# Will this change to a Trainium2 kernel pass its check?

The kernel runs 3 model parts in a row (bertl, mixerl, mpt1b) on the 8 cores of one Trainium2 chip. It is written with Tile and Bass and kept as a source tree under src/, which a build step joins into one file. The check builds it, runs it in the instruction-level simulator with the race detector on, and compares the outputs with a reference. The source before the change passes.

## The change

~~~diff
--- a/src/bertl/attention.py
+++ b/src/bertl/attention.py
@@ -1,55 +1,48 @@
+from itertools import chain
 from src.bertl import inproj, probs, scores
 from src.common.order import run, weave
 from src.common.section import Section
-def _uses(k, s, names, pairs):
-    names = names + [n for n in sorted(k.used, key=str) if isinstance(n, str)]
-    pairs = sorted({*pairs, *(n for n in k.used if not isinstance(n, str))})
-    k.used.clear()
-    for line in (s.pe, s.act, s.dve, s.pool):
-        if line.n:
-            s.ends(line.last(), *(k.a[n] for n in names), *(k.a.pairs[i] for i in pairs))
-def columns_early(k):
+def columns(k):
     nc, a, s = k.nc, k.a, k.s
     out = a.bank(7)[:, :22]
     s.dve.wait(s.pe.mark(nc.tensor.matmul(out, lhsT=a["vecs0"][:], rhs=a["ident"][:22, :22], start=True, stop=True)))
     k.free[7] = s.dve.mark(nc.vector.tensor_copy(out=a["cols0"][:], in_=out))
     s.act.wait(k.free[7])
-QK = ["q0", "q1", "kk", "k0", "k1"]
-def head0(k):
-    with Section(k, "head0") as s:
-        for j in range(3):
-            inproj.flip_tile(k, j)
-        columns_early(k)
-        run(inproj.queries_keys(k, 0, 0))
-        for j in range(3, 5):
-            inproj.flip_tile(k, j)
-        run(inproj.queries_keys(k, 0, 320))
-        _uses(k, s, [f"x{j}" for j in range(5)] + ["xT0", "ident", "wq", "wk", "cols0", "vecs0", "q0", "kk"], range(4))
-def head1(k):
-    with Section(k, "head1") as s:
-        scores.split(k, 0)
-        other = scores.both(k, 0, ((0, 4), (4, 1)))
-        for j in range(5, 8):
-            inproj.flip_tile(k, j, dve=False)
-            run(other, 2)
-        weave(inproj.queries_keys(k, 1, 0), other, 2)
-        for j in range(8, 10):
-            inproj.flip_tile(k, j, dve=False)
-            run(other, 2)
-        weave(inproj.queries_keys(k, 1, 320), other, 2)
-        scores.split(k, 1)
-        run(other)
-        other = scores.both(k, 1, ((0, 1), (1, 4)))
-        for b in range(2):
-            weave(inproj.values(k, b), other, 2)
-        run(other)
-        names = [f"x{j}" for j in range(5, 10)] + ["xT0", "xT1", "ident", "wq", "wk", "wv", "cols0", "v", "bv", "nm", "part"]
-        _uses(k, s, names + QK, range(4))
-def mix(k, chunk):
-    if k.mixing is None:
-        k.mixing = probs.pipeline(k)
-    with Section(k, f"mix{chunk}") as s:
-        while next(k.mixing) < chunk:
+def project(k):
+    flips = lambda tiles, dve: chain(*(inproj.flip_tile(k, j, dve) for j in tiles))
+    run(flips(range(3), True))
+    columns(k)
+    run(inproj.queries_keys(k, 0, 0, dve=True))
+    run(flips((3, 4), True))
+    run(inproj.queries_keys(k, 0, 320, dve=True))
+    other = scores.both(k, 0, ((0, 4), (4, 1)))
+    weave(flips((5, 6, 7), False), other)
+    weave(inproj.queries_keys(k, 1, 0), other)
+    weave(flips((8, 9), False), other)
+    run(other)
+    scores.rows(k)
+    last = inproj.queries_keys(k, 1, 320)
+    run(last, 3)
+    scores.rows(k)
+    run(last)
+    other = scores.both(k, 1, ((0, 1), (1, 4)))
+    weave(inproj.values(k, 0), other)
+    scores.rows(k)
+    weave(inproj.values(k, 1), other, 2)
+    run(other)
+    scores.rows(k)
+def attention(k):
+    a = k.a
+    with Section(k, "attention") as s:
+        project(k)
+        steps = probs.pipeline(k)
+        while next(steps) < 2:
             pass
-        _uses(k, s, [], [])
+        s.ends(s.dve.last(), a["mixA"])
+        run(steps)
+        names = [f"x{j}" for j in range(10)] + [f"p{i}" for i in range(4)]
+        names += ["xT0", "xT1", "ident", "wq", "wk", "wv", "vecs0", "cols0", "q0", "q1", "k0", "k1", "v", "bv", "nm", "part", "ls", "rec"]
+        for line in (s.pe, s.act, s.dve):
+            s.ends(line.last(), *(a[n] for n in names), *a.pairs)
+        s.ends(s.dve.last(), a["mixB"])
 
--- a/src/bertl/inproj.py
+++ b/src/bertl/inproj.py
@@ -21,21 +21,35 @@
             s.act.wait(full)
             k.free[i] = s.act.mark(nc.scalar.copy(out=dst, in_=src))
         k.xt_ready[j].append(k.free[i])
+        yield
 def turn(k):
     k.turns += 1
     return 4 + k.turns % 2
-def queries_keys(k, b, c0):
+def queries_keys(k, b, c0, dve=False):
     nc, a, s = k.nc, k.a, k.s
-    for w, bias, out in (("wq", "b_q", "q0"), ("wk", "b_k", "kk")):
+    cols = slice(b * 640 + c0, b * 640 + c0 + 320)
+    for w, bias, out in (("wq", "b_q", "q"), ("wk", "b_k", "k")):
         i = turn(k)
         bank = a.bank(i)[:, :320]
         s.pe.wait(k.free[i], *(m for j in range(5 if c0 else 3) for m in k.xt_ready[5 * b + j]))
         for n in range(8):
             mm = nc.tensor.matmul(bank, lhsT=a[w][:, n, :], rhs=a[f"xT{b}"][:, n, c0 : c0 + 320], start=n == 0, stop=n == 7)
-        s.act.wait(s.pe.mark(mm))
-        col = a["cols0"][:, COL[bias] : COL[bias] + 1]
-        k.free[i] = s.act.mark(nc.scalar.activation(out=a[out][:, b * 640 + c0 : b * 640 + c0 + 320], in_=bank, func=ACT.Identity, bias=col))
-        k.qk_ready[b] = k.free[i]
+            if n in (2, 5):
+                yield
+        full = s.pe.mark(mm)
+        for h in range(2):
+            hp = slice(64 * h, 64 * h + 64)
+            col = a["cols0"][hp, COL[bias] : COL[bias] + 1]
+            line = s.dve if h and dve else s.act
+            line.wait(full)
+            if h and dve:
+                inst = nc.vector.tensor_scalar(out=a[out + "1"][hp, cols], in0=bank[hp], scalar1=col, scalar2=None, op0=ALU.add)
+            else:
+                inst = nc.scalar.activation(out=a[f"{out}{h}"][hp, cols], in_=bank[hp], func=ACT.Identity, bias=col)
+            k.qk_ready[b, h] = line.mark(inst)
+        if dve:
+            s.pe.wait(k.qk_ready[b, 0])
+        k.free[i] = k.qk_ready[b, 1]
         yield
 def values(k, b):
     nc, a, s = k.nc, k.a, k.s
--- a/src/bertl/plan.py
+++ b/src/bertl/plan.py
@@ -26,9 +26,8 @@
     "wv": (154112, (128, 8, 128), BF, 0, 0),
     "q0": (156160, (128, 1280), BF, 0, 1),
     "q1": (158720, (128, 1280), BF, 0, 1),
-    "kk": (161280, (128, 1280), BF, 0, 1),
-    "k0": (163840, (128, 1280), BF, 0, 1),
-    "k1": (166400, (128, 1280), BF, 0, 1),
+    "k0": (161280, (128, 1280), BF, 0, 1),
+    "k1": (163840, (128, 1280), BF, 0, 1),
     "v": (168960, (128, 10, 256), BF, 0, 1),
     "nm": (174080, (128, 10, 128), BF, 0, 1),
     "mixA": (176640, (128, 8, 96), BF, 0, 1),
--- a/src/bertl/probs.py
+++ b/src/bertl/probs.py
@@ -15,7 +15,6 @@
     s.act.wait(s.pe.mark(mm), k.p_free[slot])
     e = s.act.mark(nc.scalar.activation(out=a[f"p{slot}"][:, :, :w], in_=a.pairs[i][:, :, :w], func=ACT.Exp, scale=0.125))
     k.free[2 * i] = k.free[2 * i + 1] = e
-    k.used |= {f"p{slot}", i, "q0", "q1", "k0", "k1"}
     return e, slot
 def add(k, c, r, e, slot):
     nc, a, s = k.nc, k.a, k.s
@@ -26,17 +25,21 @@
         lhsT = a["v"][:, 5 * b + r, 128 * h : 128 * h + 128]
         mm = nc.tensor.matmul(a.bank(bank + h)[:, :w], lhsT=lhsT, rhs=a[f"p{slot}"][:, h, :w], start=r == 0, stop=r == 4)
     k.p_free[slot] = k.summed = s.pe.mark(mm)
-    k.used |= {f"p{slot}", bank // 2, "v"}
 def divide(k, c):
     nc, a, s = k.nc, k.a, k.s
     _, _, n, group, m0, _ = CHUNKS[c]
     w, bank = n * 128, 4 + 2 * (c % 2)
-    b0, b1, ls, rec = a.bank(bank)[:, :w], a.bank(bank + 1)[:, :w], a["ls"][:64, :w], a["rec"][:, :w]
+    b0, b1, ls, rec = a.bank(bank)[:, :w], a.bank(bank + 1)[:, :w], a["ls"][:, :w], a["rec"][:, :w]
     s.act.wait(k.summed, k.rec_free)
-    s.act.wait(s.act.mark(nc.scalar.activation(out=ls, in_=b0[64:128], func=ACT.Ln)))
-    e = s.act.mark(nc.scalar.activation(out=rec[0:64], in_=ls, func=ACT.Exp, scale=-1.0))
+    m = s.act.mark(nc.scalar.activation(out=ls[0:64], in_=b0[64:128], func=ACT.Ln))
     s.dve.wait(k.summed, k.rec_free)
-    m = s.dve.mark(nc.vector.reciprocal(out=rec[64:128], in_=b1[0:64]))
+    if c < 2:
+        s.act.wait(m)
+        e = s.act.mark(nc.scalar.activation(out=rec[0:64], in_=ls[0:64], func=ACT.Exp, scale=-1.0))
+        m = s.dve.mark(nc.vector.reciprocal(out=rec[64:128], in_=b1[0:64]))
+    else:
+        s.act.wait(s.act.mark(nc.scalar.activation(out=ls[64:128], in_=b1[0:64], func=ACT.Ln)))
+        m = e = s.act.mark(nc.scalar.activation(out=rec, in_=ls, func=ACT.Exp, scale=-1.0))
     view = "p (j s q) -> p j s q"
     out = a["mix" + group][:].rearrange("p s (j q) -> p j s q", q=16)[:, m0 : m0 + n]
     for h, src, wait in ((1, b1, m), (0, b0, e)):
@@ -44,7 +47,6 @@
         s.dve.wait(wait)
         i0, i1 = (x[hp].rearrange(view, s=8, q=16) for x in (src, rec))
         k.free[bank + h] = k.rec_free = s.dve.mark(nc.vector.tensor_tensor(out=out[hp], in0=i0, in1=i1, op=ALU.mult))
-    k.used |= {bank // 2, "ls", "rec", "mix" + group}
 def pipeline(k):
     steps = [(c, r) for c in range(len(CHUNKS)) for r in range(5)]
     made, due, done = [], {}, -1
--- a/src/bertl/scores.py
+++ b/src/bertl/scores.py
@@ -1,22 +1,17 @@
+from src.bertl.inproj import turn
 from src.common.ctx import ALU, AX
-def split(k, b):
-    a, g, s = k.a, k.nc.gpsimd, k.s
-    c = slice(b * 640, (b + 1) * 640)
-    s.pool.wait(k.qk_ready[b])
-    for out, src in ((a["k0"][0:64, c], a["kk"][0:64, c]), (a["k1"][64:128, c], a["kk"][64:128, c]), (a["q1"][:, c], a["q0"][:, c])):
-        k.split_ready[b] = s.pool.mark(g.tensor_copy(out=out, in_=src))
-        s.pool.wait(k.split_ready[b])
 def maxima(k, b, i0, n):
-    nc, a = k.nc, k.a
+    nc, a, s = k.nc, k.a, k.s
     tiles = slice(5 * b + i0, 5 * b + i0 + n)
     keys = b * 640
     for i in range(n + 1):
         for h in range(2):
-            s, hp, bank = k.s, slice(64 * h, 64 * h + 64), a.bank(6 + h)
-            s.pe.wait(k.free[6 + h], k.qk_ready[b])
+            bank = a.bank(6 + h)
+            s.pe.wait(k.free[6 + h], k.qk_ready[b, h])
             for t in range(n) if i == n else (i,):
-                lhsT = a["q0"][hp, (5 * b + i0 + t) * 128 : (5 * b + i0 + t + 1) * 128]
-                out, rhs = (bank, a["kk"][hp, keys : keys + 512]) if i < n else (bank[:, t * 128 : (t + 1) * 128], a["kk"][hp, keys + 512 : keys + 640])
+                lhsT = a[f"q{h}"][:, (5 * b + i0 + t) * 128 : (5 * b + i0 + t + 1) * 128]
+                kh = a[f"k{h}"]
+                out, rhs = (bank, kh[:, keys : keys + 512]) if i < n else (bank[:, t * 128 : (t + 1) * 128], kh[:, keys + 512 : keys + 640])
                 mm = nc.tensor.matmul(out, lhsT=lhsT, rhs=rhs, start=True, stop=True)
             s.dve.wait(s.pe.mark(mm))
             if i < n:
@@ -25,19 +20,21 @@
                 out, src = a["part"][:, tiles, 1 - h, 1], bank[:, : n * 128].rearrange("p (t r) -> p t r", t=n)
             k.free[6 + h] = s.dve.mark(nc.vector.tensor_reduce(out=out, in_=src, axis=AX.X, op=ALU.max))
             yield
-    s = k.s
     s.dve.wait(k.free[6], k.free[7])
     dst = a["nm"][:, tiles, :].rearrange("p t (h z) -> p t h z", h=2)[:, :, :, 0]
     neg = s.dve.mark(nc.vector.tensor_reduce(out=dst, in_=a["part"][:, tiles], axis=AX.X, op=ALU.max, negate=True))
-    s.pe.wait(neg)
+    k.rows_due.append((b, i0, n, neg))
+def rows(k):
+    nc, a, s = k.nc, k.a, k.s
+    b, i0, n, neg = k.rows_due.pop(0)
+    i = turn(k)
+    s.pe.wait(k.free[i], neg)
     for t in range(n):
-        mm = nc.tensor.matmul(a.bank(6)[:, t * 128 : (t + 1) * 128], lhsT=a["nm"][:, 5 * b + i0 + t, :], rhs=a["ident"][:], start=True, stop=True)
-    s.act.wait(s.pe.mark(mm), k.split_ready[b])
+        mm = nc.tensor.matmul(a.bank(i)[:, t * 128 : (t + 1) * 128], lhsT=a["nm"][:, 5 * b + i0 + t, :], rhs=a["ident"][:], start=True, stop=True)
+    s.act.wait(s.pe.mark(mm))
     cols = slice((5 * b + i0) * 128, (5 * b + i0 + n) * 128)
-    nc.scalar.copy(out=a["q0"][64:65, cols], in_=a.bank(6)[64:65, : n * 128])
-    k.free[6] = s.act.mark(nc.scalar.copy(out=a["q1"][0:1, cols], in_=a.bank(6)[0:1, : n * 128]))
-    k.row_ready[b] = k.free[6]
-    yield
+    nc.scalar.copy(out=a["q0"][64:65, cols], in_=a.bank(i)[64:65, : n * 128])
+    k.free[i] = k.row_ready[b] = s.act.mark(nc.scalar.copy(out=a["q1"][0:1, cols], in_=a.bank(i)[0:1, : n * 128]))
 def both(k, b, parts):
     for i0, n in parts:
         yield from maxima(k, b, i0, n)
--- a/src/common/consts.py
+++ b/src/common/consts.py
@@ -8,8 +8,12 @@
         i = s.pool.mark(nc.gpsimd.affine_select(
             out=a["ident"][:], in_=a["ident"][:], compare_op=ALU.not_equal, fill=1.0, base=0, pattern=[[-1, 128]], channel_multiplier=1,
         ))
-        k0, k1 = a["k0"], a["k1"]
-        for ap, value in ((a["nm"][:], 0.0), (a["v"][:], 1.0), (k0[64:128], 0.0), (k1[0:64], 0.0), (k0[64:65], 1.0), (k1[0:1], 1.0)):
+        q0, q1, k0, k1 = (a[n] for n in ("q0", "q1", "k0", "k1"))
+        s.pool.wait(i)
+        for ap, value in (
+            (q0[64:128], 0.0), (q1[0:64], 0.0), (k0[64:128], 0.0), (k1[0:64], 0.0), (k0[64:65], 1.0), (k1[0:1], 1.0),
+            (a["nm"][:], 0.0), (a["v"][:], 1.0),
+        ):
             zeros = s.pool.mark(nc.gpsimd.memset(ap, value))
             s.pool.wait(zeros)
         nc.vector.memset(a["ones"][:], 1.0)
@@ -23,7 +27,7 @@
             for j in range(tiles):
                 m = s.dve.mark(nc.vector.tensor_copy(out=a[name][:, j, 16 * j : 16 * j + 16], in_=a["s16"][:]))
         s.ends(m, *(a[n] for n in ("ident", "ones", "s16", "selA", "selB")))
-        s.ends(zeros, *(a[n] for n in ("nm", "v", "k0", "k1")))
+        s.ends(zeros, q0, q1, k0, k1, a["nm"], a["v"])
 def columns(k, vecs, cols, bank):
     nc, a = k.nc, k.a
     at = a[vecs].shape[0]
--- a/src/common/ctx.py
+++ b/src/common/ctx.py
@@ -12,7 +12,6 @@
         self.free = [None] * 8
         self.turns = self.pair_turn = self.p_turn = self.unit = 0
         self.p_free = [None] * 4
-        self.used = set()
-        self.xt_ready, self.qk_ready, self.v_ready, self.split_ready, self.row_ready = {}, {}, {}, {}, {}
-        self.mixing = self.summed = self.rec_free = None
+        self.xt_ready, self.qk_ready, self.v_ready, self.row_ready, self.rows_due = {}, {}, {}, {}, []
+        self.summed = self.rec_free = None
 
--- a/src/schedule.py
+++ b/src/schedule.py
@@ -1,4 +1,5 @@
-from src.bertl import attention, rows
+from src.bertl import rows
+from src.bertl.attention import attention
 from src.bertl import config as bertl
 from src.bertl import loads as bertl_loads
 from src.bertl import plan as bertl_plan
@@ -51,13 +52,10 @@
 def first_link(k):
     a = k.a
     with Link(k, "attention", 4, [a[n][:] for n in ("recvA", "recvB", "allxA0", "allxA1")]) as link:
-        attention.head0(k)
-        attention.head1(k)
         rows.residual(k)
         rows.biases(k)
-        attention.mix(k, 2)
+        attention(k)
         link.scatter(a["recvA"][:], a["mixA"][:], "R p S t -> S p R t")
-        attention.mix(k, 3)
         k.nc.scalar.preload_act_table_set("gelu_apprx_tanh_and_others")
         link.scatter(a["recvB"][:], a["mixB"][:], "R p S t -> S p R t")
         rows.out_proj(k, "A")
~~~

## Review

The diff replaces sections head0, head1 and mix by one Section named attention, in src/bertl/attention.py, and relies on s.ends for each tile. Where is Section defined, and which modules open one?

~~~text
$ grep -rnE 'Section|def (ends|wait|mark|last|run|weave|pairs|bank)\b|\.ends\(' src
src/mpt1b/rows.py:3:from src.common.section import Section
src/mpt1b/rows.py:9:    with Section(k, "mpt_norm") as s:
src/mpt1b/rows.py:13:        s.ends(m, x, ln, a["pn"])
src/mpt1b/rows.py:16:    with Section(k, "mpt_flip") as s:
src/mpt1b/rows.py:28:            s.ends(e, a["pnT"], a.pairs[2])
src/mpt1b/rows.py:29:        s.ends(full, a["pn"], a["ident"])
src/mpt1b/rows.py:32:    with Section(k, "mpt_gains") as s:
src/mpt1b/rows.py:40:        s.ends(s.act.last(), a["phT"], a["palln"], a["cols1"])
src/mpt1b/rows.py:41:        s.ends(s.dve.last(), a["phT"], a["palln"], a["cols1"])
src/mpt1b/rows.py:45:    with Section(k, f"finish_p{i}") as s:
src/mpt1b/rows.py:53:        s.ends(full, a["ident"], a["y1"], a["s16"], a[f"prp{i}"])
src/mpt1b/rows.py:54:        s.ends(e, a[f"y2_{i}"], a.pairs[2 + i % 4 // 2])
src/bertl/rows.py:5:from src.common.section import Section
src/bertl/rows.py:9:    with Section(k, "residual") as s:
src/bertl/rows.py:13:        s.ends(m, a["xbA"], a["xbB"], a["xoA"], a["xoB"], a["r_bo"])
src/bertl/rows.py:16:    with Section(k, "biases") as s:
src/bertl/rows.py:18:        s.ends(m, a["r_bab"], a["r_ba"], a["r_bd"])
src/bertl/rows.py:23:    with Section(k, "out_proj" + g) as s:
src/bertl/rows.py:37:        s.ends(full, a["recv" + g], a["wo"])
src/bertl/rows.py:38:        s.ends(m, a.pairs[pair], a["xb" + g], a[sn], a[f"ln{i}"], a["nrm" + g])
src/bertl/rows.py:44:    with Section(k, "flip" + g) as s:
src/bertl/rows.py:47:            s.ends(m, x1T, a.pairs[pair], a["cols0"])
src/bertl/rows.py:48:        s.ends(s.pe.last(), a["nrm" + g], a["ident"])
src/bertl/rows.py:55:    with Section(k, "keep" + g) as s:
src/bertl/rows.py:62:            s.ends(m, a["hi"], a["lo"])
src/bertl/rows.py:63:        s.ends(m, a[sn], a[tn], a[f"ln{i}"], a["r_ga"], a["r_bab"])
src/bertl/rows.py:70:    with Section(k, "add_up" + g) as s:
src/bertl/rows.py:77:        s.ends(m, a.pairs[pair], *(a[src] for _, src in parts))
src/bertl/rows.py:79:            s.ends(m, a["sel" + g])
src/bertl/rows.py:81:            s.ends(m, a["ident"])
src/bertl/rows.py:88:    with Section(k, "second_norm" + g) as s:
src/bertl/rows.py:100:        s.ends(m, a.pairs[pair], ln, a[tn], y0, a["r_gm"], a["r_bm"], *([a[sn]] if g == "B" else []))
src/bertl/attention.py:3:from src.common.section import Section
src/bertl/attention.py:10:            s.ends(line.last(), *(k.a[n] for n in names), *(k.a.pairs[i] for i in pairs))
src/bertl/attention.py:19:    with Section(k, "head0") as s:
src/bertl/attention.py:29:    with Section(k, "head1") as s:
src/bertl/attention.py:51:    with Section(k, f"mix{chunk}") as s:
src/schedule.py:19:def run(tc, ins, outs):
src/common/warm.py:1:from src.common.section import Section
src/common/warm.py:4:    with Section(k, "warm") as s:
(82 lines in all)
~~~

The grep showed Section imported from src/common/section.py and opened in both rows.py files, attention.py and src/common/warm.py; the definitions lay past the printed lines. How does Section.ends attach a tile's release, and which object do wait and mark belong to?

~~~text
$ cat -n src/common/section.py | sed -n '1,80p'
1	class Line:
2	    def __init__(self, section, eng, sem):
3	        self.section, self.eng, self.sem, self.n, self.seen = section, eng, sem, 0, {}
4	    def mark(self, inst):
5	        inst.then_inc(self.sem, 1)
6	        self.n += 1
7	        return self, self.n
8	    def wait(self, *marks):
9	        for m in marks:
10	            if m is not None and m[0].section is self.section and self.seen.get(m[0], 0) < m[1]:
11	                self.eng.wait_ge(m[0].sem, m[1])
12	                self.seen[m[0]] = m[1]
13	    def last(self):
14	        return (self, self.n) if self.n else None
15	class Sems:
16	    def __init__(self, tc):
17	        names = ("pe", "act", "dve", "pool")
18	        self.sets = [{n: tc.alloc_semaphore(f"{n}_{i}") for n in names} for i in range(3)]
19	        self.turn = 0
20	    def take(self):
21	        self.turn += 1
22	        return self.sets[self.turn % len(self.sets)]
23	class Section:
24	    def __init__(self, k, name):
25	        self.k, self.name = k, name
26	    def __enter__(self):
27	        nc, sems = self.k.nc, self.k.sems.take()
28	        self.pe = Line(self, nc.tensor, sems["pe"])
29	        self.act = Line(self, nc.scalar, sems["act"])
30	        self.dve = Line(self, nc.vector, sems["dve"])
31	        self.pool = Line(self, nc.gpsimd, sems["pool"])
32	        self.done = {}
33	        self.k.s = self
34	        self.guard = self.k.tc.tile_critical(name=self.name, done=self.done)
35	        self.guard.__enter__()
36	        return self
37	    def ends(self, mark, *tensors):
38	        if mark[0].section is self:
39	            self.done.setdefault((mark[0].sem, mark[1]), []).extend(t[:] for t in tensors)
40	    def __exit__(self, *exc):
41	        if exc[0] is None:
42	            for line in (self.pe, self.act, self.dve, self.pool):
43	                if line.n:
44	                    self.done.setdefault((line.sem, line.n), [])
45	        return self.guard.__exit__(*exc)
~~~

The same grep showed first_link's neighbour run at line 19 of src/schedule.py, the file whose order the diff changes. In which order are loads, sections, residual, biases, scatters and the warm section emitted there, and which tiles does the Link hold?

~~~text
$ cat -n src/schedule.py | sed -n '1,80p'
1	from src.bertl import attention, rows
2	from src.bertl import config as bertl
3	from src.bertl import loads as bertl_loads
4	from src.bertl import plan as bertl_plan
5	from src.common import consts, mlp, plan, stream
6	from src.common.arena import Arena, plan_of
7	from src.common.ctx import BF, Ctx
8	from src.common.exchange import Link
9	from src.common.section import Sems
10	from src.common.warm import warm
11	from src.mixerl import channels, tokens
12	from src.mixerl import config as mixerl
13	from src.mixerl import loads as mixerl_loads
14	from src.mixerl import plan as mixerl_plan
15	from src.mpt1b import loads as mpt1b_loads
16	from src.mpt1b import plan as mpt1b_plan
17	from src.mpt1b import rows as mpt1b_rows
18	from src.mpt1b.config import LAG, PIECES
19	def run(tc, ins, outs):
20	    k = Ctx(tc, ins, outs)
21	    k.a = Arena(tc.nc, plan_of([plan.PLAN, bertl_plan.PLAN, mixerl_plan.PLAN, mpt1b_plan.PLAN]))
22	    k.sems, k.stream = Sems(tc), stream.Stream(k)
23	    k.every = [tc.nc.dram_tensor(f"every{i}", list(o.shape), BF) for i, o in enumerate(outs[:2])]
24	    k.pieces = [tc.nc.dram_tensor(f"piece{i}", [128, 512], BF) for i in range(len(PIECES))]
25	    with tc.manual_schedule():
26	        tc.nc.scalar.preload_act_table_set("natural_log_exp_and_others")
27	        bertl_loads.head(k)
28	        consts.matrices(k)
29	        warm(k, 12, 3)
30	        k.pid = tc.nc.sync.partition_id()
31	        bertl_loads.own_rows(k)
32	        k.stream.use(stream.BODY)
33	        bertl_loads.rest(k)
34	        bertl_loads.vectors(k, "vecs1", mixerl.VECS)
35	        mixerl_loads.weights(k)
36	        first_link(k)
37	        second_link(k)
38	        third_link(k)
39	        fourth_link(k)
40	def up(k, w, x, hid, m, layer):
41	    cols, col = ("cols0", bertl.COL["b_up"]) if layer == "bertl" else ("cols1", mixerl.COL["b_c0up"])
42	    mlp.up(k, k.a[w], k.a[x], k.a[hid], m, k.a[cols], col)
43	def send_part(k, link, dst, src):
44	    link.scatter(k.a[dst][:], k.a[src][:], "R (S q) n -> S (R q) n", S=8)
45	def rows_out(k, link, i, first, last, src):
46	    dst = k.every[i][128 * first : 128 * last, :].rearrange("(j r q) c -> j r q c", r=8, q=16)
47	    link.gather(dst, src, "R (j q) c -> S j R q c", q=16)
48	def copy_out(k, i, tiles):
49	    for j in tiles:
50	        k.nc.sync.dma_start(out=k.outs[i][128 * j : 128 * j + 128, :], in_=k.every[i][128 * j : 128 * j + 128, :])
51	def first_link(k):
52	    a = k.a
53	    with Link(k, "attention", 4, [a[n][:] for n in ("recvA", "recvB", "allxA0", "allxA1")]) as link:
54	        attention.head0(k)
55	        attention.head1(k)
56	        rows.residual(k)
57	        rows.biases(k)
58	        attention.mix(k, 2)
59	        link.scatter(a["recvA"][:], a["mixA"][:], "R p S t -> S p R t")
60	        attention.mix(k, 3)
61	        k.nc.scalar.preload_act_table_set("gelu_apprx_tanh_and_others")
62	        link.scatter(a["recvB"][:], a["mixB"][:], "R p S t -> S p R t")
63	        rows.out_proj(k, "A")
64	        rows.out_proj(k, "B")
65	        rows.flip(k, "A")
66	        for c in range(2):
67	            link.gather(a[f"allxA{c}"][:], a["x1TA"][:, c], "R p k t -> S p R k t")
68	def second_link(k):
69	    a = k.a
70	    with Link(k, "tokens", 9, [a["allxB"][:], *(a[f"rp{j}"][:] for j in range(6)), a["ht"][:], a["ot"][:]]) as link:
71	        for m in range(4):
72	            up(k, "wu", "allxA0", "hidA0", m, "bertl")
73	        rows.flip(k, "B")
74	        link.gather(a["allxB"][:], a["x1TB"][:], "R p k t -> S p R k t")
75	        consts.columns(k, "vecs1", "cols1", 5)
76	        rows.keep(k, "A")
77	        for j in range(3):
78	            mlp.down(k, a["wd"], a["hidA0"], j, a[f"part{j}"])
79	            send_part(k, link, f"rp{j}", f"part{j}")
80	        for m in range(4):
~~~

Section passes its done map to tc.tile_critical, and the diff of schedule.py puts residual and biases ahead of attention, where the listing from before the change has them after head1; Line.wait skips marks of other sections. The hazards are the early mixA release, semaphore reuse across three sets, PSUM banks in rows, q0 row order, and k.free. Where in the library is tile_critical?

~~~text
$ grep -rnE 'done\b.*(critical|sem)|def tile_critical|critical.*done|done: ' lib/concourse
(library or docs, not printed)
~~~

Section's done map is passed on line 34, and its handling is still unread. For the PSUM hazard of flip_tile, queries_keys and rows, which bank does each code path in src/bertl/inproj.py take, which free mark guards it, and what do values and flip_tile wait on?

~~~text
$ cat -n src/bertl/inproj.py | sed -n '1,70p'
1	from src.bertl.config import COL
2	from src.common.ctx import ACT, ALU
3	def flip_tile(k, j, dve=True):
4	    nc, a, s = k.nc, k.a, k.s
5	    x, out = a[f"x{j}"], a[f"xT{j // 5}"]
6	    c = slice(j % 5 * 128, (j % 5 + 1) * 128)
7	    k.xt_ready[j] = []
8	    for half in range(2):
9	        i = 2 * (j % 2) + half
10	        bank = a.bank(i)
11	        s.pe.wait(k.free[i])
12	        for n in range(4):
13	            f = 4 * half + n
14	            mm = nc.tensor.matmul(bank[:, n * 128 : (n + 1) * 128], lhsT=x[:, f::8], rhs=a["ident"][:], start=True, stop=True)
15	        full = s.pe.mark(mm)
16	        src, dst = bank.rearrange("p (n t) -> p n t", n=4), out[:, 4 * half : 4 * half + 4, c]
17	        if half and dve:
18	            s.dve.wait(full)
19	            k.free[i] = s.dve.mark(nc.vector.tensor_copy(out=dst, in_=src))
20	        else:
21	            s.act.wait(full)
22	            k.free[i] = s.act.mark(nc.scalar.copy(out=dst, in_=src))
23	        k.xt_ready[j].append(k.free[i])
24	def turn(k):
25	    k.turns += 1
26	    return 4 + k.turns % 2
27	def queries_keys(k, b, c0):
28	    nc, a, s = k.nc, k.a, k.s
29	    for w, bias, out in (("wq", "b_q", "q0"), ("wk", "b_k", "kk")):
30	        i = turn(k)
31	        bank = a.bank(i)[:, :320]
32	        s.pe.wait(k.free[i], *(m for j in range(5 if c0 else 3) for m in k.xt_ready[5 * b + j]))
33	        for n in range(8):
34	            mm = nc.tensor.matmul(bank, lhsT=a[w][:, n, :], rhs=a[f"xT{b}"][:, n, c0 : c0 + 320], start=n == 0, stop=n == 7)
35	        s.act.wait(s.pe.mark(mm))
36	        col = a["cols0"][:, COL[bias] : COL[bias] + 1]
37	        k.free[i] = s.act.mark(nc.scalar.activation(out=a[out][:, b * 640 + c0 : b * 640 + c0 + 320], in_=bank, func=ACT.Identity, bias=col))
38	        k.qk_ready[b] = k.free[i]
39	        yield
40	def values(k, b):
41	    nc, a, s = k.nc, k.a, k.s
42	    for t0, n in ((0, 4), (4, 1)):
43	        i = turn(k)
44	        bank = a.bank(i)
45	        s.pe.wait(k.free[i], *(m for j in range(5) for m in k.xt_ready[5 * b + j]))
46	        for t in range(n):
47	            for f in range(8):
48	                lhsT = a[f"xT{b}"][:, f, (t0 + t) * 128 : (t0 + t + 1) * 128]
49	                mm = nc.tensor.matmul(bank[:, t * 128 : (t + 1) * 128], lhsT=lhsT, rhs=a["wv"][:, f, :], start=f == 0, stop=f == 7)
50	            if t < n - 1:
51	                yield
52	        s.dve.wait(s.pe.mark(mm))
53	        src = bank[:, : n * 128].rearrange("p (t h e) -> p t h e", t=n, h=2)
54	        bias = a["bv"][:].rearrange("p (h e) -> p h e", h=2).unsqueeze(1).broadcast_to([128, n, 2, 64])
55	        dst = a["v"][:, 5 * b + t0 : 5 * b + t0 + n, :].rearrange("p t (x e) -> p t x e", x=4)[:, :, 0:4:3, :]
56	        k.free[i] = s.dve.mark(nc.vector.tensor_tensor(out=dst, in0=src, in1=bias, op=ALU.add))
57	        k.v_ready[b] = k.free[i]
58	        yield
~~~

For the probability pipeline that now runs in the same section as the projections, which of the pair slots, p slots, banks and row_ready marks does src/bertl/probs.py take and wait on before it writes, and what value does pipeline yield at each chunk?

~~~text
$ cat -n src/bertl/probs.py | sed -n '1,80p'
1	from src.common.ctx import ACT, ALU
2	LAG = 2
3	CHUNKS = ((0, 0, 3, "A", 0, 2), (0, 3, 2, "A", 3, 1), (1, 0, 1, "A", 5, 0), (1, 1, 4, "B", 0, 0))
4	def score(k, c, r):
5	    nc, a, s = k.nc, k.a, k.s
6	    b, t0, n = CHUNKS[c][:3]
7	    w = n * 128
8	    cols = slice((5 * b + t0) * 128, (5 * b + t0 + n) * 128)
9	    keys = slice((5 * b + r) * 128, (5 * b + r + 1) * 128)
10	    i = k.pair_turn = (k.pair_turn + 1) % 2
11	    slot = k.p_turn = (k.p_turn + 1) % 4
12	    s.pe.wait(k.free[2 * i], k.row_ready[b])
13	    for h in range(2):
14	        mm = nc.tensor.matmul(a.pairs[i][:, h, :w], lhsT=a[f"k{h}"][:, keys], rhs=a[f"q{h}"][:, cols], start=True, stop=True)
15	    s.act.wait(s.pe.mark(mm), k.p_free[slot])
16	    e = s.act.mark(nc.scalar.activation(out=a[f"p{slot}"][:, :, :w], in_=a.pairs[i][:, :, :w], func=ACT.Exp, scale=0.125))
17	    k.free[2 * i] = k.free[2 * i + 1] = e
18	    k.used |= {f"p{slot}", i, "q0", "q1", "k0", "k1"}
19	    return e, slot
20	def add(k, c, r, e, slot):
21	    nc, a, s = k.nc, k.a, k.s
22	    b, _, n = CHUNKS[c][:3]
23	    w, bank = n * 128, 4 + 2 * (c % 2)
24	    s.pe.wait(e, k.free[bank], k.free[bank + 1], k.v_ready[b])
25	    for h in range(2):
26	        lhsT = a["v"][:, 5 * b + r, 128 * h : 128 * h + 128]
27	        mm = nc.tensor.matmul(a.bank(bank + h)[:, :w], lhsT=lhsT, rhs=a[f"p{slot}"][:, h, :w], start=r == 0, stop=r == 4)
28	    k.p_free[slot] = k.summed = s.pe.mark(mm)
29	    k.used |= {f"p{slot}", bank // 2, "v"}
30	def divide(k, c):
31	    nc, a, s = k.nc, k.a, k.s
32	    _, _, n, group, m0, _ = CHUNKS[c]
33	    w, bank = n * 128, 4 + 2 * (c % 2)
34	    b0, b1, ls, rec = a.bank(bank)[:, :w], a.bank(bank + 1)[:, :w], a["ls"][:64, :w], a["rec"][:, :w]
35	    s.act.wait(k.summed, k.rec_free)
36	    s.act.wait(s.act.mark(nc.scalar.activation(out=ls, in_=b0[64:128], func=ACT.Ln)))
37	    e = s.act.mark(nc.scalar.activation(out=rec[0:64], in_=ls, func=ACT.Exp, scale=-1.0))
38	    s.dve.wait(k.summed, k.rec_free)
39	    m = s.dve.mark(nc.vector.reciprocal(out=rec[64:128], in_=b1[0:64]))
40	    view = "p (j s q) -> p j s q"
41	    out = a["mix" + group][:].rearrange("p s (j q) -> p j s q", q=16)[:, m0 : m0 + n]
42	    for h, src, wait in ((1, b1, m), (0, b0, e)):
43	        hp = slice(64 * h, 64 * h + 64)
44	        s.dve.wait(wait)
45	        i0, i1 = (x[hp].rearrange(view, s=8, q=16) for x in (src, rec))
46	        k.free[bank + h] = k.rec_free = s.dve.mark(nc.vector.tensor_tensor(out=out[hp], in0=i0, in1=i1, op=ALU.mult))
47	    k.used |= {bank // 2, "ls", "rec", "mix" + group}
48	def pipeline(k):
49	    steps = [(c, r) for c in range(len(CHUNKS)) for r in range(5)]
50	    made, due, done = [], {}, -1
51	    for i in range(len(steps) + LAG):
52	        if i < len(steps):
53	            made.append(score(k, *steps[i]))
54	        if i >= LAG:
55	            c, r = steps[i - LAG]
56	            add(k, c, r, *made[i - LAG])
57	            if r == 4:
58	                due[i + CHUNKS[c][5]] = c
59	        if i in due:
60	            done = due[i]
61	            divide(k, done)
62	        yield done
~~~

The grep put tile_critical at lib/concourse/tile_rust.pyi:849. From inproj.py and the diff a further hazard appears: DVE's columns copy writes cols0, then its tensor_scalar reads cols0 as scalar1 after waiting on PE's mark alone, without its own mark k.free[7]. What do the docs say orders accesses of one engine?

~~~text
$ grep -rnE '[Ss]ame[- ]engine|same queue|own (earlier|previous|writes|results)|race detector|in[- ]order|back-to-back|scalar (operand|pointer)|drain' docs
(library or docs, not printed)
~~~

The grep answered with docs/trainium-docs/engines/02-vector-engine.md lines 325 to 354: on trn2 in the default relaxed ordering mode, the pipeline drain does not protect a statistic that the very next DVE op reads as its per-partition scalar with no semaphore between, and a separate rule on hangs makes an exception for held instructions. Do held quadrant instructions shield the pair tensor_copy into cols0, then tensor_scalar with scalar1 from cols0?

~~~text
$ cat -n docs/trainium-docs/engines/02-vector-engine.md | sed -n '318,362p'
(library or docs, not printed)
~~~

Those lines report, from trn2 in the default relaxed ordering mode, that a [P,1] tensor_reduce result was stale when the very next DVE op took it as its per-partition scalar with no semaphore between, and tie held instructions to the hang report; they did not say whether holding settles a data race. PE's first q1 result waits for xT tiles, not cols0. Which text in the libraries rules on unwaited same-engine reads?

~~~text
$ grep -rnE '([Rr]ace|RAW|read-after-write).*(same[- ]engine|same queue|program order|in[- ]order|one engine|held)|([Ss]ame[- ]engine|program order).*([Rr]ace|RAW|read-after-write|semaphore)|race_detect.*(held|pipelin|strict)' lib/concourse
(library or docs, not printed)
~~~

Those library hits ruled nothing on DVE reads without a wait, so the detector's handling of held instructions stays open. From the moved k0 and k1, the enlarged ls slice and the rows_due.pop, other hazards remain: which plan entries start in bytes 156000 to 169999, and how do run and weave step generators?

~~~text
$ grep -rnE '": \(1(5[6-9]|6[0-9])[0-9]{3}, |"ls": |"cols0": |next\(|def (weave|run|drain)|islice|for _ in' src
src/bertl/plan.py:27:    "q0": (156160, (128, 1280), BF, 0, 1),
src/bertl/plan.py:28:    "q1": (158720, (128, 1280), BF, 0, 1),
src/bertl/plan.py:29:    "kk": (161280, (128, 1280), BF, 0, 1),
src/bertl/plan.py:30:    "k0": (163840, (128, 1280), BF, 0, 1),
src/bertl/plan.py:31:    "k1": (166400, (128, 1280), BF, 0, 1),
src/bertl/plan.py:32:    "v": (168960, (128, 10, 256), BF, 0, 1),
src/bertl/attention.py:52:        while next(k.mixing) < chunk:
src/schedule.py:19:def run(tc, ins, outs):
src/common/warm.py:7:        for _ in range(n):
src/common/order.py:2:def run(steps, n=None):
src/common/order.py:4:        if next(steps, _END) is _END:
src/common/order.py:8:def weave(steps, other, ratio=1):
src/common/order.py:9:    while next(steps, _END) is not _END:
src/common/plan.py:10:    "cols0": (3328, (128, 22), F32, 0, 3),
src/common/norms.py:14:    for _ in range(3):
~~~

The grep answered for entries written by literal offset: src/bertl/plan.py:27-32 hold q0 to v, with k0 and k1 moving to 161280 and 163840; order.py:8 gives weave ratio 1. No line showed ls. Which shape has ls, and which plan entries of this file could still reach the bytes of k0 and k1?

~~~text
$ cat -n src/bertl/plan.py | sed -n '1,60p'
1	from src.common.ctx import BF, F32
2	PLAN = {
3	    "part": (4384, (128, 10, 2, 2), F32, 0, 1),
4	    "bv": (4544, (128, 128), BF, 0, 0),
5	    "wo": (34816, (128, 8, 1024), BF, 0, 1),
6	    "hi": (34816, (96, 1024), BF, 2, 3),
7	    "lo": (36864, (96, 1024), BF, 2, 3),
8	    "hidB": (38912, (128, 4, 4, 128), BF, 3, 4),
9	    "wu": (51200, (128, 8, 512), BF, 0, 3),
10	    "wd": (59392, (128, 4, 1024), BF, 0, 4),
11	    "recvA": (86016, (128, 8, 96), BF, 0, 1),
12	    "recvB": (87552, (128, 8, 64), BF, 0, 1),
13	    "y0B": (86016, (64, 1024), BF, 4, 4),
14	    "allxA0": (88576, (128, 8, 8, 48), BF, 0, 2),
15	    "allxA1": (94720, (128, 8, 8, 48), BF, 0, 2),
16	    "allxB": (100864, (128, 8, 8, 64), BF, 1, 3),
17	    "xT0": (129536, (128, 8, 640), BF, 0, 0),
18	    "xT1": (139776, (128, 8, 640), BF, 0, 0),
19	    "s": (133632, (128, 1024), F32, 1, 2),
20	    "t": (137728, (128, 1024), F32, 1, 4),
21	    "s2": (141824, (128, 1024), F32, 1, 4),
22	    "x1TA": (145920, (128, 2, 8, 48), BF, 1, 1),
23	    "t2": (145920, (128, 1024), F32, 2, 4),
24	    "wq": (150016, (128, 8, 128), BF, 0, 0),
25	    "wk": (152064, (128, 8, 128), BF, 0, 0),
26	    "wv": (154112, (128, 8, 128), BF, 0, 0),
27	    "q0": (156160, (128, 1280), BF, 0, 1),
28	    "q1": (158720, (128, 1280), BF, 0, 1),
29	    "kk": (161280, (128, 1280), BF, 0, 1),
30	    "k0": (163840, (128, 1280), BF, 0, 1),
31	    "k1": (166400, (128, 1280), BF, 0, 1),
32	    "v": (168960, (128, 10, 256), BF, 0, 1),
33	    "nm": (174080, (128, 10, 128), BF, 0, 1),
34	    "mixA": (176640, (128, 8, 96), BF, 0, 1),
35	    "mixB": (178176, (128, 8, 64), BF, 0, 1),
36	    "xbA": (183808, (96, 1024), F32, 0, 1),
37	    "xbB": (187904, (64, 1024), F32, 0, 1),
38	    "xoA": (192000, (96, 1024), BF, 0, 0),
39	    "xoB": (194048, (64, 1024), BF, 0, 0),
40	    "nrmB": (192000, (64, 1024), BF, 1, 2),
41	    "nrmA": (196096, (96, 1024), BF, 1, 1),
42	    "r_bab": (198144, (96, 1024), F32, 0, 2),
43	    "x1TB": (202240, (128, 8, 64), BF, 2, 2),
44	    "hidA0": (203264, (128, 4, 3, 128), BF, 2, 2),
45	    "hidA1": (206336, (128, 4, 3, 128), BF, 2, 2),
46	    "y0A": (209408, (96, 1024), BF, 2, 4),
47	}
48	for _i, _n in enumerate(("bo", "ga", "ba", "gm", "bm", "bd")):
49	    PLAN["r_" + _n] = (67584 + 2048 * _i, (96, 1024), BF, 0, 4 if _n in ("gm", "bm") else 2)
50	for _i in range(4):
51	    PLAN[f"p{_i}"] = (109056 + 2048 * _i, (128, 2, 512), BF, 1, 1)
52	PLAN["ls"] = (117248, (128, 512), F32, 1, 1)
53	PLAN["rec"] = (119296, (128, 512), F32, 1, 1)
54	for _j in range(10):
55	    PLAN[f"x{_j}"] = (109056 + 2048 * _j, (128, 1024), BF, 0, 0)
56	for _j in range(6):
57	    PLAN[f"part{_j}"] = (109056 + 2048 * _j, (128, 1024), BF, 2, 3)
58	    PLAN[f"rp{_j}"] = (121344 + 2048 * _j, (128, 1024), BF, 1, 3)
59	for _j in range(4):
60	    PLAN[f"part{6 + _j}"] = (43008 + 2048 * _j, (128, 1024), BF, 3, 4)
~~~

ls is (128, 512), and p0-p3, ls and rec share bytes of x0-x5; PE's earlier x reads precede the score and sum marks that writers await, so that pair closes. The cols0 read on DVE stays. What do the docs say of ordering inside tile_critical, of done, and of unwaited pairs there?

~~~text
$ grep -rnE 'tile_critical|race detector (reports|flags|treats|counts|knows)|[Rr]ace.*(DVE|Vector|ScalarE|same engine|in-order)|same engine.*(wait|race|order)|unwaited' docs
(library or docs, not printed)
~~~

docs/trainium-docs/programming-models/02-tile.md line 118 says that Tile leaves the instructions of a section body without waits on each other, also on a single engine, so the order of the copy into cols0 and its read is left to the kernel. The lines did not settle the details of done, so the mixA release and semaphore-set reuse remain open. Does the check report an unordered DVE write and read of cols0?

## Verdict

1. The change moves the head 1 bias addition for the first block (b=0) from ACT to DVE, where tensor_scalar reads cols0 as scalar1.
2. Before, ACT made q0 and kk after s.act.wait(k.free[7]), the mark of DVE's tensor_copy into cols0. The new columns still gives that wait to ACT alone.
3. For the first q1, DVE waits for full, PE's mark. PE's q matmuls wait for free[5], still None, and xt_ready of tiles 0-2: DVE marks 1-3, one per flip. The cols0 copy is DVE mark 4, so full does not imply it. Section.py:8-12 waits only for the marks passed. The later k addition is covered, since PE first waits for qk_ready[0,0], an ACT mark after free[7].
4. Tile leaves the instructions of a critical body without waits on each other, also on one engine, and the engine page describes, for trn2 in the default relaxed ordering mode, a stale [P,1] tensor_reduce result read by the very next DVE op as its scalar with no semaphore between. Whether held quadrants excuse the pair in the detector was not shown; likely not.
5. Closed: p0-p3, ls and rec share bytes with x0-x5, but writers await PE marks after PE's x reads. The k0 and k1 ranges end before v. ls has 128 partitions. Score's banks 0-3 are covered by row_ready, an ACT mark after the last ACT flips.
6. Open: the early mixA release, semaphore-set reuse and the consts release; weighed as less likely to fail. The cols0 read weighs most: a data race.

Forecast: data race.

## The check

~~~text
tile_stack_bertl_mixerl_mpt1b.py: 32 modules, 1147 lines
E   concourse.bass_interp.WorkerRaceCondition: Worker process crashed during simulation: 1 (exit code 1), 2 (exit code 1), 3 (exit code 1), 4 (exit code 1), 5 (exit code 1), 6 (exit code 1), 7 (exit code 1), 8 (exit code 1)
E   Worker 1 raised bass_rust.RaceCondition: Single-core race (core 0)
E   READ(timed_kernel/cols0_464) without proper synchronization with prior op WRITE(timed_kernel/cols0_464) which is DVE instruction #18, but this READ is only synchronized with DVE instructions through #17.
E   Prior Instruction I-465 : DVE TensorCopy wait:S[pe_2]>=1 out=[dt.float32@timed_kernel/cols0_464_set:[[22, 128], [1, 22]]] in=[dt.float32@pair3_set+512:[[1024, 128], [1, 22]]]  update:S[dve_2]++1 layer=timed_kernel
E   Current Instruction I-482 : DVE TensorScalarPtr wait:S[pool_1]>=10 out=[dt.bfloat16@timed_kernel/q1_185_set+81920:[[1280, 64], [1, 320]]] in=[dt.float32@pair2_set+66048:[[1024, 64], [1, 320]], dt.float32@timed_kernel/cols0_464_set+1408:[[22, 64], [1, 1]]] op0=AluOpType.add reverse0=False op1=AluOpType.bypass reverse1=False apply_transpose=False is_tensor_scalar_addr=False is_scalar_tensor_tensor=False is_tensor_tensor_scan=False negate_second_output=False  update:S[dve_2]++1 layer=timed_kernel
E   Prior WRITE AP: PhysicalAccessPattern(ap=[[22, 128], [1, 22]], offset=0, dtype=dt.float32, dynamic_ap_info=None, memref='timed_kernel/cols0_464', memsetref='timed_kernel/cols0_464_set', shape_register=None, bass_ap=None)
E   Current READ AP: PhysicalAccessPattern(ap=[[22, 64], [1, 1]], offset=1408, dtype=dt.float32, dynamic_ap_info=None, memref='timed_kernel/cols0_464', memsetref='timed_kernel/cols0_464_set', shape_register=None, bass_ap=None)
E   Shadow view of prior WRITE:108
E   Shadow view of current READ:135
E   Prior Instruction Traceback:
E     File "test_sim_stack_bertl_mixerl_mpt1b.py", line 1161, in test_tile_stack_bertl_mixerl_mpt1b
E       _rtest()
E     File "test_sim_stack_bertl_mixerl_mpt1b.py", line 867, in test_tile_stack_bertl_mixerl_mpt1b
E       _ret = tile_stack_bertl_mixerl_mpt1b_kernel(tc, ins, outs)
E     File "src/main.py:6, in tile_stack_bertl_mixerl_mpt1b_kernel
E       schedule__run(tc, ins, outs)
E     File "src/schedule.py:37, in schedule__run
E       schedule__first_link(k)
E     File "src/schedule.py:57, in schedule__first_link
E       bertl_attention__attention(k)
E     File "src/bertl/attention.py:37, in bertl_attention__attention
E       bertl_attention__project(k)
E     File "src/bertl/attention.py:14, in bertl_attention__project
E       bertl_attention__columns(k)
E     File "src/bertl/attention.py:9, in bertl_attention__columns
E       k.free[7] = s.dve.mark(nc.vector.tensor_copy(out=a["cols0"][:], in_=out))
E   Current Instruction Traceback:
E     File "test_sim_stack_bertl_mixerl_mpt1b.py", line 1161, in test_tile_stack_bertl_mixerl_mpt1b
E       _rtest()
E     File "test_sim_stack_bertl_mixerl_mpt1b.py", line 867, in test_tile_stack_bertl_mixerl_mpt1b
E       _ret = tile_stack_bertl_mixerl_mpt1b_kernel(tc, ins, outs)
E     File "src/main.py:6, in tile_stack_bertl_mixerl_mpt1b_kernel
E       schedule__run(tc, ins, outs)
E     File "src/schedule.py:37, in schedule__run
E       schedule__first_link(k)
E     File "src/schedule.py:57, in schedule__first_link
E       bertl_attention__attention(k)
E     File "src/bertl/attention.py:37, in bertl_attention__attention
E       bertl_attention__project(k)
E     File "src/bertl/attention.py:15, in bertl_attention__project
...
E     File "src/bertl/inproj.py:46, in bertl_inproj__queries_keys
E       inst = nc.vector.tensor_scalar(out=a[out + "1"][hp, cols], in0=bank[hp], scalar1=col, scalar2=None, op0=common_ctx__ALU.add)
E   caused by RuntimeError: in instruction I-482: OpDebugInfo(OpDebugInfoData { op_name: None, tensorizer_id: None, filename: Some("tile_stack_bertl_mixerl_mpt1b.py"), lineno: Some(130), bass_funcname: Some("bertl_inproj__queries_keys"), kernel_name: Some("test_tile_stack_bertl_mixerl_mpt1b:timed_kernel"), 
E   (The other workers' errors are in this exception's `raised`, and on stderr.)
1 failed
~~~

## Finding the cause

The check answered yes: a RaceCondition names cols0, written by DVE instruction 18 and read by TensorScalarPtr synchronized through 17. The trace points to attention.py:9 and inproj.py:46. Which waits follow the tensor_copy in columns now?

~~~text
$ cat -n src/bertl/attention.py | sed -n '1,48p'
1	from itertools import chain
2	from src.bertl import inproj, probs, scores
3	from src.common.order import run, weave
4	from src.common.section import Section
5	def columns(k):
6	    nc, a, s = k.nc, k.a, k.s
7	    out = a.bank(7)[:, :22]
8	    s.dve.wait(s.pe.mark(nc.tensor.matmul(out, lhsT=a["vecs0"][:], rhs=a["ident"][:22, :22], start=True, stop=True)))
9	    k.free[7] = s.dve.mark(nc.vector.tensor_copy(out=a["cols0"][:], in_=out))
10	    s.act.wait(k.free[7])
11	def project(k):
12	    flips = lambda tiles, dve: chain(*(inproj.flip_tile(k, j, dve) for j in tiles))
13	    run(flips(range(3), True))
14	    columns(k)
15	    run(inproj.queries_keys(k, 0, 0, dve=True))
16	    run(flips((3, 4), True))
17	    run(inproj.queries_keys(k, 0, 320, dve=True))
18	    other = scores.both(k, 0, ((0, 4), (4, 1)))
19	    weave(flips((5, 6, 7), False), other)
20	    weave(inproj.queries_keys(k, 1, 0), other)
21	    weave(flips((8, 9), False), other)
22	    run(other)
23	    scores.rows(k)
24	    last = inproj.queries_keys(k, 1, 320)
25	    run(last, 3)
26	    scores.rows(k)
27	    run(last)
28	    other = scores.both(k, 1, ((0, 1), (1, 4)))
29	    weave(inproj.values(k, 0), other)
30	    scores.rows(k)
31	    weave(inproj.values(k, 1), other, 2)
32	    run(other)
33	    scores.rows(k)
34	def attention(k):
35	    a = k.a
36	    with Section(k, "attention") as s:
37	        project(k)
38	        steps = probs.pipeline(k)
39	        while next(steps) < 2:
40	            pass
41	        s.ends(s.dve.last(), a["mixA"])
42	        run(steps)
43	        names = [f"x{j}" for j in range(10)] + [f"p{i}" for i in range(4)]
44	        names += ["xT0", "xT1", "ident", "wq", "wk", "wv", "vecs0", "cols0", "q0", "q1", "k0", "k1", "v", "bv", "nm", "part", "ls", "rec"]
45	        for line in (s.pe, s.act, s.dve):
46	            s.ends(line.last(), *(a[n] for n in names), *a.pairs)
47	        s.ends(s.dve.last(), a["mixB"])
~~~

The lines answered: columns gives only ACT a wait on k.free[7] at attention.py:10; no DVE wait follows the copy. The message's count of 17 against 18 matches one missing mark. Does one DVE wait on its own mark make the check pass?

The race detector names a read of cols0 by DVE TensorScalarPtr I-482, synchronized through DVE instruction 17, while the write is DVE TensorCopy I-465, instruction 18. The copy is attention.py:9 and the read is inproj.py:46, the b_q column for q1. DVE marks 1 to 3 come from the flips of tiles 0 to 2, and the copy is mark 4. Before the first q1, DVE waits for PE's mark full. PE's q matmuls wait for the xt_ready marks, which reach DVE mark 3 and do not imply mark 4. The line that follows the copy, attention.py:10, gives the wait on k.free[7] to ACT alone. The change moved the head 1 bias of block 0 from ACT to DVE and set this off, because Tile adds no wait between the copy and the read, which lie in one section body.

~~~diff
--- a/src/bertl/attention.py
+++ b/src/bertl/attention.py
@@ -8,6 +8,7 @@
     s.dve.wait(s.pe.mark(nc.tensor.matmul(out, lhsT=a["vecs0"][:], rhs=a["ident"][:22, :22], start=True, stop=True)))
     k.free[7] = s.dve.mark(nc.vector.tensor_copy(out=a["cols0"][:], in_=out))
     s.act.wait(k.free[7])
+    s.dve.wait(k.free[7])
 def project(k):
     flips = lambda tiles, dve: chain(*(inproj.flip_tile(k, j, dve) for j in tiles))
     run(flips(range(3), True))
~~~

The kernel likely passes: DVE then waits for its own mark 4 before its first read of cols0, and later DVE reads follow in the same queue. The mixA release, the semaphore-set reuse and the consts release were not read to the end, so a second fault there stays possible.

~~~text
tile_stack_bertl_mixerl_mpt1b.py: 32 modules, 1148 lines
Relative error of output 0 in the simulator: 3.112e-03
Relative error of output 1 in the simulator: 4.527e-03
Relative error of output 2 in the simulator: 5.284e-03
1 passed
~~~

## Why

In src/bertl/attention.py of the changed source, columns fills the tile cols0 with a DVE tensor_copy and gives the wait on its mark, k.free[7], to ACT alone. The change moved the head 1 bias of block 0 in src/bertl/inproj.py from ACT to a DVE tensor_scalar that reads cols0. Before the first such read, DVE waited for PE's mark, but of DVE's marks PE's q matmuls had waited only up to 3; the copy is mark 4. The check raised RaceCondition: the read was synchronized through DVE instruction 17, and the write was instruction 18. Adding s.dve.wait(k.free[7]) in columns, the one edit, made the check pass.

In these runs, the reads of cols0 in queries_keys held where each engine making them had first waited for the copy's mark; DVE's first read raced where DVE, the copying engine, had not.

Read before the verdict: src/common/section.py:1-80, src/schedule.py:1-80, src/bertl/inproj.py:1-70, src/bertl/probs.py:1-80, docs/trainium-docs/engines/02-vector-engine.md:318-362, src/bertl/plan.py:1-60.
